# Will this change to a Trainium2 kernel pass its check?

The kernel runs 3 model parts in a row (ast, owsm, falcon3) on the 8 cores of one Trainium2 chip. It is written with Tile and Bass and kept as a source tree under src/, which a build step joins into one file. The check builds it, runs it in the instruction-level simulator with the race detector on, and compares the outputs with a reference. The source before the change passes.

## The change

~~~diff
--- a/src/ast/attend.py
+++ b/src/ast/attend.py
@@ -23,8 +23,7 @@
         done.append(s.dve.step(nc.vector.tensor_tensor(out, mixed, root, ALU.mult)))
         return done[-1]
     values = project.Values(s, l, relayed)
-    values.part(0)
-    Pipeline(s, tiles, lambda t: t % 2 == 1, part, finish).run({1: lambda: values.part(1), 2: lambda: values.part(2), 3: values.ready})
+    Pipeline(s, tiles, lambda t: t % 2 == 1, part, finish).run({0: lambda: values.part(0), 1: lambda: values.part(1), 2: lambda: values.part(2), 3: values.ready})
     arrived, free = s.exchange.scatter(f"scatter_a{l}", got(a), sent(a), "R p s b t -> s p b (R t)", [done[-1]])
     s.free.give("send", free)
     return arrived
--- a/src/ast/config.py
+++ b/src/ast/config.py
@@ -1,8 +1,8 @@
 LAYERS, D, KT, FF = 2, 768, 6, 3072
 Q, HALF = 320, 40
 Q_TILES = ((0, 107), (107, 107), (214, 106))
-LOADS = [("a0up5", "a1oB"), ("a1down3", "out1")]
-EXCHANGES = ["gather_a0a", "gather_a0b", "scatter_a0", "gather_a1a", "gather_a1b", "scatter_a1", "y0"]
+LOADS = [("a0down1", "a1up2"), ("a1down5", "out1")]
+EXCHANGES = ["scatter_a0", "gather_a1a", "gather_a1b", "scatter_a1", "y0"]
 TURN_BANKS, OUT_BANKS, BACK_BANKS, UP_BANKS, BIAS_BANK, WARM_BANK = (4, 5), (0, 1), (4, 5), (2, 3, 6, 7), 7, 6
 WARM_NORM, WARM_GATHER, WARM_SCATTER, WARM_FEED = 10, (5, 9), 6, 5
 
--- /dev/null
+++ b/src/ast/first.py
@@ -0,0 +1,114 @@
+import concourse.bass as bass
+from concourse import mybir
+from src.ast import project
+from src.ast.config import BIAS_BANK, D, HALF, KT, Q
+from src.common import norm, warm
+from src.common.arena import C, P
+from src.common.order import Loads
+ALU, ACT = mybir.AluOpType, mybir.ActivationFunctionType
+GROUPS = ((0, 1), (2, 3), (4,))
+CORES = ((0, 3), (3, 6), (6, 8))
+BANKS = ((1, 5), (6, 7), (6, 7))
+BLOCKS = ((192, 0, 0, 2), (320, 128, 4, 3))
+ROOT, SHIFT = 10, 15
+def load(s):
+    x, marks = s.ins["ast_x"][:, :].rearrange("(i p) f -> p i f", p=P), []
+    for lo, hi in ((0, 1), (1, 3), (3, 5)):
+        loads = Loads(s.tc, f"x{lo}")
+        loads.start(s.nc.sync.dma_start(out=s.a["xall"][:, lo:hi], in_=x[:, lo:hi]))
+        marks += [loads.all()] * (hi - lo)
+    return marks
+class First:
+    def __init__(self, s, landed):
+        self.s, self.nc, self.landed = s, s.nc, landed
+        self.root, self.centred, self.turned, self.ready = {}, {}, {}, {}
+        self.half = bass.ds((s.core(s.pe) % 2) * HALF, HALF)
+    def col(self, at, n=1):
+        return self.s.a["stats"][:, at:at + n]
+    def stats(self, i):
+        s, nc, v, act = self.s, self.nc, self.s.dve, self.s.act
+        v.wait(self.landed[i])
+        for h in range(2):
+            mark = v.step(nc.vector.bn_stats(s.a["small"][:, 12 * i + 6 * h:12 * i + 6 * h + 6], s.a["xall"][:, i, 384 * h:384 * h + 384]))
+        v.wait(mark)
+        act.wait(v.step(nc.vector.bn_aggr(self.col(2 * i, 2), s.a["small"][:, 12 * i:12 * i + 12])))
+        act.wait(act.step(nc.scalar.activation(self.col(ROOT + i), self.col(2 * i + 1), ACT.Ln, bias=self.col(norm.EPS))))
+        self.root[i] = act.step(nc.scalar.activation(self.col(ROOT + i), self.col(ROOT + i), ACT.Exp, scale=-0.5))
+    def centre(self, i):
+        s, nc, v, act, out, x = self.s, self.nc, self.s.dve, self.s.act, self.s.a["xhats"][:, i], self.s.a["xall"][:, i]
+        v.wait(self.root[i])
+        if i % 4 == 0:
+            self.centred[i] = v.step(nc.vector.tensor_scalar(out, x, self.col(2 * i), self.col(ROOT + i), ALU.subtract, ALU.mult))
+        else:
+            act.wait(v.step(nc.vector.tensor_scalar(self.col(SHIFT + i), self.col(2 * i), self.col(ROOT + i), -1.0, ALU.mult, ALU.mult)))
+            self.centred[i] = act.step(nc.scalar.activation(out, x, ACT.Identity, bias=self.col(SHIFT + i), scale=self.col(ROOT + i)))
+    def place(self, g, k):
+        n = 128 * len(GROUPS[g])
+        return BANKS[g][k // 3], self.s.a.bank_bf(BANKS[g][k // 3], 1024)[:, n * (k % 3):n * (k % 3) + n]
+    def turn(self, g, j):
+        s = self.s
+        s.pe.wait(self.centred[GROUPS[g][j]])
+        if j == 0:
+            s.free.take(s.pe, of=BANKS[g])
+        for k in range(KT):
+            mm = self.nc.tensor.transpose(self.place(g, k)[1][:, 128 * j:128 * j + 128], s.a["xhats"][:, GROUPS[g][j], 128 * k:128 * k + 128], s.a["ident"][:])
+        self.turned[g] = s.pe.step(mm)
+    def gains(self, g):
+        s, nc, t = self.s, self.nc, 128 * GROUPS[g][0]
+        for k in range(KT):
+            (b, ps), gain, bias = self.place(g, k), s.cols[0].col("a0g_a", k), s.cols[0].col("a0b_a", k)
+            line, out = (s.act, s.dve)[k // 3], s.a["hallk"][:, k, t:t + 128 * len(GROUPS[g])]
+            line.wait(self.turned[g], s.cols[0].ready)
+            if line is s.dve:
+                self.ready[g, k] = line.step(nc.vector.tensor_scalar(out, ps, gain, bias, ALU.mult, ALU.add))
+            else:
+                self.ready[g, k] = line.step(nc.scalar.activation(out, ps, ACT.Identity, bias=bias, scale=gain))
+            s.free.give(b, self.ready[g, k])
+    def keys_and_queries(self, g, tiles=range(KT), blocks=BLOCKS):
+        s, a, pe, w = self.s, self.s.a, self.s.pe, self.s.stream.get("a0qkv")
+        t, n, (c0, c1) = 128 * GROUPS[g][0], 128 * len(GROUPS[g]), CORES[g]
+        for k in tiles:
+            pe.wait(self.ready[g, k])
+            queries = a["hallk"][:, k, :].rearrange("p (c t) -> p c t", c=C)[:, c0:c1, self.half]
+            for klo, qlo, kb, qb in blocks:
+                if k == 0 and g != 1:
+                    s.free.take(pe, of=[kb + g // 2, *([] if g else [qb])])
+                out = a.bank(kb + t // 512, 512)[:, t % 512:t % 512 + n]
+                self.nc.tensor.matmul(out, w[:, k, klo:klo + 128], a["hallk"][:, k, t:t + n], start=k == 0 and g != 1, stop=k == KT - 1, skip_group_check=True)
+                mm = self.nc.tensor.matmul(a.bank(qb, Q)[:, HALF * c0:HALF * c1], w[:, k, qlo:qlo + 128], queries, start=k == 0 and g == 0, stop=k == KT - 1, skip_group_check=True)
+        return pe.step(mm)
+def run(s, landed, meanwhile):
+    f = First(s, landed)
+    s.pe.wait(landed[0])
+    warm.keep(s, 0, 6, s.a["xall"][:, 0])
+    for i in (0, 1):
+        f.stats(i)
+    s.cols[0].turn(s.ident, BIAS_BANK)
+    for i in (0, 1):
+        f.centre(i)
+        f.turn(0, i)
+    f.stats(2)
+    f.gains(0)
+    f.stats(3)
+    for i in (2, 3):
+        f.centre(i)
+    f.keys_and_queries(0)
+    biases, row = project.biases(s, 0)
+    for j in (0, 1):
+        f.turn(1, j)
+    f.stats(4)
+    f.gains(1)
+    f.centre(4)
+    f.keys_and_queries(1, range(3))
+    f.turn(2, 0)
+    f.keys_and_queries(1, range(3, KT))
+    f.gains(2)
+    meanwhile()
+    marks = []
+    for block in range(2):
+        done = f.keys_and_queries(2, blocks=BLOCKS[block:block + 1])
+        kb = BLOCKS[block][2]
+        keys = s.a.psum[:, kb:kb + 2, :].rearrange("p b f -> p (b f)")[:, 0:640].rearrange("p (i c) -> p i c", i=1)
+        marks.append(project.evacuate(s, block, keys, (done, done), biases))
+    return marks, [row]
+
--- a/src/ast/layer.py
+++ b/src/ast/layer.py
@@ -1,12 +1,15 @@
-from src.ast import attend, feed, norm, output, project
+from src.ast import attend, feed, first, norm, output, project
 from src.ast.config import LOADS
 def run(s, l, x, halves, others, each):
-    got = norm.attention(s, l, x, halves)
-    others[0]()
-    folded, biases = project.prepare(s, l)
-    s.stream.allow(LOADS[l][0], s.pe.last())
-    ready = project.keys_and_queries(s, l, got, folded, biases)
-    arrived = attend.run(s, l, ready, project.relay(s, got))
+    if l == 0:
+        ready, relayed = first.run(s, halves, others[0])
+    else:
+        got = norm.attention(s, l, x, halves)
+        others[0]()
+        folded, biases = project.prepare(s, l)
+        s.stream.allow(LOADS[l][0], s.pe.last())
+        ready, relayed = project.keys_and_queries(s, l, got, folded, biases), project.relay(s, got)
+    arrived = attend.run(s, l, ready, relayed)
     s.stream.allow(LOADS[l][1], s.exchange.left(f"scatter_a{l}"))
     others[1]()
     out = output.run(s, l, arrived)
--- a/src/ast/project.py
+++ b/src/ast/project.py
@@ -7,12 +7,15 @@
 QA, QB, KA, KB = range(4)
 COLUMNS = {QA: ("q", 0), QB: ("q", 128), KA: ("k", 0), KB: ("k", 128)}
 PART = {"q": 0, "k": 192, "v": 384}
+def biases(s, l):
+    _, columns = fold.bias_columns(s, BIAS_BANK, 0, [(f"a{l}b_{n}", lo, [], []) for n, lo in COLUMNS.values()], [s.qrows.ready()])
+    return columns, fold.value_row(s, BIAS_BANK, f"a{l}b_v", 192, [], [])[1]
 def prepare(s, l):
     w = s.stream.get(f"a{l}qkv", s.pe, s.dve)
     norm_bias = [s.cols[0].col16(f"a{l}b_a", k) for k in range(KT)]
     columns = [(f"a{l}b_{n}", lo, [w[:, k, PART[n] + lo:PART[n] + lo + 128] for k in range(KT)], norm_bias) for n, lo in COLUMNS.values()]
     _, biases = fold.bias_columns(s, BIAS_BANK, 0, columns, [s.qrows.ready(), s.cols[0].ready])
-    used, row = fold.value_row(s, BIAS_BANK, f"a{l}b_v", [w[:, k, 384:576] for k in range(KT)], norm_bias)
+    used, row = fold.value_row(s, BIAS_BANK, f"a{l}b_v", 192, [w[:, k, 384:576] for k in range(KT)], norm_bias)
     s.pe.wait(row)
     return fold.gains(s, w, w, [s.cols[0].col(f"a{l}g_a", k) for k in range(KT)], [used]), biases
 def bias(s, c, rows=slice(0, 128)):
@@ -36,22 +39,21 @@
                 mm = nc.tensor.matmul(a.bank(b, Q), w[:, k, lo:lo + 128], rhs(k), start=k == 0, stop=k == KT - 1)
             if h:
                 done[b] = pe.step(mm)
-    marks = []
-    for block, c, kb, qb in ((0, KA, (0, 1), 2), (1, KB, (4, 5), 3)):
-        n = (128, 64)[block]
-        s.act.wait(done[kb[1]], biases)
-        out = a["kt"][0:n, block, :].rearrange("p (i c) -> p i c", i=2)
-        copied = s.act.step(nc.scalar.activation(out, a.bank(kb[0], Q, 2)[0:n], ACT.Identity, bias=bias(s, c, slice(0, n))))
-        for b in kb:
-            s.free.give(b, copied)
-        s.dve.wait(done[qb], biases)
-        for h in range(2 - block):
-            rows = slice(64 * h, 64 * h + 64)
-            out = a["qt"][rows, block, Q * h:Q * h + Q]
-            mark = s.dve.step(nc.vector.tensor_scalar(out, a.bank(qb, Q)[rows], bias(s, (QA, QB)[block], rows), 0.125, ALU.add, ALU.mult))
-        marks.append((copied, mark))
-        s.free.give(qb, mark)
-    return marks
+    return [evacuate(s, i, a.bank(4 * i, Q, 2), (done[4 * i + 1], done[2 + i]), biases) for i in range(2)]
+def evacuate(s, block, keys, done, biases):
+    nc, a, n, (kb, qb) = s.nc, s.a, (128, 64)[block], ((0, 2), (4, 3))[block]
+    s.act.wait(done[0], biases)
+    out = a["kt"][0:n, block, :].rearrange("p (i c) -> p i c", i=keys.shape[1])
+    copied = s.act.step(nc.scalar.activation(out, keys[0:n], ACT.Identity, bias=bias(s, (KA, KB)[block], slice(0, n))))
+    for b in (kb, kb + 1):
+        s.free.give(b, copied)
+    s.dve.wait(done[1], biases)
+    for h in range(2 - block):
+        rows = slice(64 * h, 64 * h + 64)
+        out = a["qt"][rows, block, Q * h:Q * h + Q]
+        mark = s.dve.step(nc.vector.tensor_scalar(out, a.bank(qb, Q)[rows], bias(s, (QA, QB)[block], rows), 0.125, ALU.add, ALU.mult))
+    s.free.give(qb, mark)
+    return copied, mark
 def relay(s, got):
     nc, a = s.nc, s.a
     for h in range(2):
@@ -59,14 +61,14 @@
         for i in range(2):
             src = a["hall"][:, 4 * i:4 * i + 4].rearrange("p c (k t) -> p k c t", k=KT)[:, 3 * h:3 * h + 3]
             mark = s.pool.step(nc.gpsimd.tensor_copy(a["hallk"][:, 3 * h:3 * h + 3].rearrange("p k (c t) -> p k c t", c=C)[:, :, 4 * i:4 * i + 4], src))
-    return mark
+    return [mark]
 class Values:
     def __init__(self, s, l, relayed):
         self.s, self.l, self.relayed, self.marks = s, l, relayed, []
     def part(self, i):
         s, nc, a, pe = self.s, self.s.nc, self.s.a, self.s.pe
         b, n, w = (6, 7, 6)[i], (2, 2, 1)[i], s.stream.get(f"a{self.l}qkv")
-        pe.wait(self.relayed)
+        pe.wait(*self.relayed)
         s.free.take(pe, of=[b])
         for j in range(n):
             t, out = 128 * (2 * i + j), a.bank(b, 384)[:, 192 * j:192 * j + 192]
--- a/src/common/arena.py
+++ b/src/common/arena.py
@@ -30,7 +30,7 @@
 OVER = [
     plan([("raw", [P, 2, P], F32)], FIXED["hidt"][0]), plan([("u32", [P, 1024], F32)], FIXED["hidt"][0]), plan([("biased", [P, 2, 640], F32)], FIXED["hidt"][0]),
     plan([("mixn", [P, 672], BF)], FIXED["send"][0]), plan([("toeplitz", [P, 2, 1152], BF)], OWSM["pair"][0]), plan([("hankel", [P, 2, 1152], BF)], OWSM["mtaps"][0] + 7680),
-    plan([("stage", [P, 3, P], BF)], OWSM["gated"][0]),
+    plan([("stage", [P, 3, P], BF)], OWSM["gated"][0]), plan([("xall", [P, 5, 768], BF)], OWSM["taps"][0]), plan([("xhats", [P, 5, 768], BF)], OWSM["mtaps"][0]),
     plan([("fall", [P, C, 8 * T], BF), ("fh", [P, 16, 96], BF), ("fsilu", [P, 2, 384], F32), ("fhid", [P, 8, 96], BF)], ATTEND["hallk"][0]),
     plan([("fpart", [P, 2048], BF), ("fgot", [P, C, 256], BF), ("fres", [P, 256], BF), ("ffin", [P, 256], BF), ("fout", [P, C, 256], BF)], OWSM["taps"][0]),
 ]
--- a/src/common/fold.py
+++ b/src/common/fold.py
@@ -6,7 +6,7 @@
     s.free.take(pe, of=[bank])
     ps = s.a.bank(bank, n)
     for i, (name, lo, tiles, norm_bias) in enumerate(columns):
-        nc.tensor.matmul(ps[:, i:i + 1], s.qrows.row(name, lo, 128), s.qrows.pick(name, 1), start=True, stop=False)
+        mm = nc.tensor.matmul(ps[:, i:i + 1], s.qrows.row(name, lo, 128), s.qrows.pick(name, 1), start=True, stop=not tiles)
         for k, w in enumerate(tiles):
             mm = nc.tensor.matmul(ps[:, i:i + 1], w, norm_bias[k], start=False, stop=k == len(tiles) - 1)
     used = pe.step(mm)
@@ -14,11 +14,11 @@
     done = s.dve.step(nc.vector.tensor_copy(s.a["biases"][:, at:at + n], ps))
     s.free.give(bank, done)
     return used, done
-def value_row(s, bank, name, tiles, norm_bias):
-    nc, pe, n = s.nc, s.pe, tiles[0].shape[-1]
+def value_row(s, bank, name, n, tiles, norm_bias):
+    nc, pe = s.nc, s.pe
     s.free.take(pe, of=[bank])
     ps = s.a.bank(bank, n)
-    nc.tensor.matmul(ps, s.qrows.pick(name, 128), s.qrows.row(name, 0, n), start=True, stop=False)
+    mm = nc.tensor.matmul(ps, s.qrows.pick(name, 128), s.qrows.row(name, 0, n), start=True, stop=not tiles)
     for k, w in enumerate(tiles):
         mm = nc.tensor.matmul(ps, norm_bias[k].broadcast_to([128, 128]), w, start=False, stop=k == len(tiles) - 1)
     used = pe.step(mm)
--- a/src/common/setup.py
+++ b/src/common/setup.py
@@ -1,5 +1,8 @@
+from src.ast import config as ast_config
+from src.ast import first
 from src.ast import plan as ast_plan
 from src.common import consts, norm
+import concourse.bass as bass
 from src.common.arena import T
 from src.common.order import Loads
 from src.common.vectors import Columns, Rows
@@ -7,26 +10,31 @@
 from src.owsm import plan as owsm_plan
 def begin(s):
     nc, a, ins = s.nc, s.a, s.ins
-    x = Loads(s.tc, "x")
-    x.start(nc.sync.dma_start(out=a["y_bf"][0:T, 0:768], in_=ins["ast_x"][:, :]))
-    s.stream.allow("a0qkv")
+    landed = first.load(s)
     s.table("natural_log_exp")
     for c, eps in ((norm.EPS, 1e-5), (norm.EPS6, 1e-6)):
         s.act.wait(s.dve.step(nc.vector.memset(a["stats"][:, c:c + 1], eps)))
     s.ident = consts.identity(s)
+    s.core(s.pe)
     s.pe.wait(s.ident)
     s.cols = [Columns(s, s.act, 0, ast_plan.columns(ins), ast_plan.BIAS16)]
     s.qrows = Rows(s, "qrows", s.sp, ast_plan.projection_rows(ins) + owsm_plan.projection_rows(ins), consts.fill(s, s.dve, "qrows"))
-    s.rows = Rows(s, "rows", s.sp, ast_plan.rows(ins) + owsm_plan.rows(ins), consts.fill(s, s.pool, "rows"))
-    return x.all()
+    s.stream.allow("a0qkv")
+    zeroed = consts.fill(s, s.pool, "rows")
+    s.filled = [consts.fill(s, s.pool, n) for n in ("qt", "kt", "send", "vrow")][-1]
+    s.rows = Rows(s, "rows", s.sp, ast_plan.rows(ins) + owsm_plan.rows(ins), zeroed)
+    s.stream.allow(ast_config.LOADS[0][0])
+    return landed
 def rest(s):
     nc, a, ins = s.nc, s.a, s.ins
-    s.act.step(nc.scalar.copy(a["x"][0:T, 0:768], a["y_bf"][0:T, 0:768]))
-    s.cols[0].turn(s.ident, 0)
-    s.dve.wait(*[consts.fill(s, s.pool, n) for n in ("qt", "kt", "send", "vrow")][-1:])
-    s.act.wait(s.pool.last())
+    x = Loads(s.tc, "own")
+    x.start(nc.sync.dma_start(out=a["y_bf"][0:T, 0:768], in_=ins["ast_x"][bass.ds(s.core(s.sp) * T, T), :]))
+    s.pool.wait(x.all())
+    s.own = s.pool.step(nc.gpsimd.tensor_copy(a["x"][0:T, 0:768], a["y_bf"][0:T, 0:768]))
+    s.free.give("y_bf", s.own)
+    s.dve.wait(s.filled)
+    s.act.wait(s.filled)
     s.flip = consts.flip(s)
-    for line in (s.pe, s.pool, s.sp):
-        s.core(line)
-    s.cols += [Columns(s, s.act, 1, owsm_plan.columns(ins) + owsm_plan.taps(ins), owsm_plan.BIAS16, 16), Columns(s, s.act, 2, owsm_plan.merge_taps(ins) + falcon_plan.columns(ins))]
+    s.core(s.pool)
+    s.cols += [Columns(s, s.sp, 1, owsm_plan.columns(ins) + owsm_plan.taps(ins), owsm_plan.BIAS16, 16), Columns(s, s.sp, 2, owsm_plan.merge_taps(ins) + falcon_plan.columns(ins))]
 
--- a/src/common/warm.py
+++ b/src/common/warm.py
@@ -1,7 +1,8 @@
-def keep(s, bank, n):
+def keep(s, bank, n, rows=None):
     s.free.take(s.pe, of=[bank])
-    s.pe.wait(s.qrows.ready())
-    rows = s.a["qrows"]
+    if rows is None:
+        s.pe.wait(s.qrows.ready())
+        rows = s.a["qrows"]
     for _ in range(n):
         mm = s.nc.tensor.matmul(s.a.bank(bank, 512), rows[:, 0:128], rows[:, 0:512], start=True, stop=True)
     s.pe.step(mm)
--- a/src/main.py
+++ b/src/main.py
@@ -1,7 +1,7 @@
 from src import schedule
 ALL, QUAD = ("core_a", "core_b", "hbm"), ("core_a", "core_b")
 def input_shard_spec():
-    spec = {"ast_x": (ALL, None), "owsm_pos_bias": (ALL, None)}
+    spec = {"owsm_pos_bias": (ALL, None)}
     for n in "qkv":
         spec |= {f"ast_w_{n}": (None, None, QUAD), f"ast_b_{n}": (None, QUAD), f"owsm_w_{n}": (None, ALL), f"owsm_b_{n}": (ALL,)}
     return spec | {"falcon3_w_gate": (None, ALL), "falcon3_w_up": (None, ALL), "falcon3_w_down": (ALL, None)}
--- a/src/owsm/project.py
+++ b/src/owsm/project.py
@@ -8,7 +8,7 @@
     nc, v, w = s.nc, s.dve, s.stream.get("oqkv", s.pe, s.dve)
     norm_bias = [s.cols[1].col16("b_a", k) for k in range(KT)]
     _, biases = fold.bias_columns(s, BIAS_BANK, 0, [(f"b_{n}", 0, [w[:, i, k, :] for k in range(KT)], norm_bias) for i, n in enumerate("qk")], [])
-    used, row = fold.value_row(s, BIAS_BANK, "b_v", [w[:, V, k, :] for k in range(KT)], norm_bias)
+    used, row = fold.value_row(s, BIAS_BANK, "b_v", 128, [w[:, V, k, :] for k in range(KT)], norm_bias)
     s.pe.wait(row)
     by_tile = w[:].rearrange("p n k f -> p k n f")
     v.wait(fold.gains(s, by_tile, by_tile, [s.cols[1].col("g_a", k) for k in range(KT)], [used]))
--- a/src/schedule.py
+++ b/src/schedule.py
@@ -35,10 +35,10 @@
         s = self.s
         s.nc.sync.dma_start(out=out[:, :], in_=self.rows[:, :], max_dma_last_dim=512, cond=s.core(s.sp) == 0)
 def ast(s):
-    x, loaded = s.a["y_bf"], setup.begin(s)
-    halves = [(loaded, ast_norm.stats(s, x)(b, loaded)) for b in range(2)]
+    x, halves = s.a["x"], setup.begin(s)
     clean, made, hankel = [], [], []
     def columns():
+        s.dve.wait(s.own)
         for i, c in enumerate(s.cols[1:]):
             c.turn(s.ident, ast_config.TURN_BANKS[i])
         clean.append(edges.clear(s))
@@ -55,7 +55,6 @@
         others = [bias if l else first, nothing if l else columns, lambda: diagonals(l)]
         each = owsm_norm.stats(s) if l == ast_config.LAYERS - 1 else ast_norm.stats(s, s.a["x"])
         halves = ast_layer.run(s, l, x, halves, others, each)
-        x = s.a["x"]
     return halves, made[-1], clean[0]
 def run(tc, ins, outs):
     s = State(tc, ins, outs)
~~~

## Review

The diff puts xall over OWSM["taps"] and xhats over OWSM["mtaps"] in src/common/arena.py. Where do those offsets lie, which other tiles share the bytes, and how are banks defined?

~~~text
$ cat -n src/common/arena.py | sed -n '1,75p'
1	from concourse import mybir
2	BF, F32 = mybir.dt.bfloat16, mybir.dt.float32
3	BASE, END = 16512, 229344
4	P, T, C = 128, 80, 8
5	def size(shape, dtype):
6	    n = 1
7	    for d in shape[1:]:
8	        n *= d
9	    return -(-n * (2 if dtype == BF else 4) // 32) * 32
10	def plan(entries, at):
11	    out = {}
12	    for name, shape, dtype in entries:
13	        out[name] = (at, shape, dtype)
14	        at += size(shape, dtype)
15	    return out, at
16	FIXED, AT = plan([
17	    ("ident", [P, P], BF), ("flip", [P, P], BF), ("cols", [P, 384], F32), ("cols16", [P, 32], BF), ("rows", [P, 1024], BF), ("qrows", [P, 640], BF),
18	    ("stats", [P, 64], F32), ("small", [P, 64], F32), ("roots", [P, 16], BF), ("rootb", [P, 2, 320], BF), ("biases", [P, 16], F32), ("x", [P, 1024], F32), ("y_bf", [P, 1024], BF),
19	    ("xhat", [P, 1024], BF), ("xmine", [P, 8 * T], BF), ("hmine", [P, 8, T], BF), ("yt", [P, 8, T], BF), ("hall", [P, C, 6 * T], BF), ("send", [P, 672], BF),
20	    ("recv", [P, C * 84], BF), ("vrow", [P, 192], BF), ("hidt", [P, 24, T], BF), ("spare", [P, 640], BF),
21	], BASE)
22	ATTEND, ATTEND_END = plan([
23	    ("hallk", [P, 6, C * T], BF), ("qt", [P, 2, 640], BF), ("kt", [P, 2, 640], BF), ("v", [P, 5, 192], BF), ("prob", [P, 3, 640], BF), ("probt", [P, 2, 5, P], BF),
24	], AT)
25	OWSM, OWSM_END = plan([
26	    ("hloc", [P, 8, T], BF), ("aext", [P, 8, 82], BF), ("uext", [P, 8, 86], BF), ("edge", [P, 2, 40], BF), ("edges", [P, 10, 2, 40], BF),
27	    ("valid", [P, 96], BF), ("pick", [P, 2, 96], BF), ("gated", [P, 8, 82], BF), ("pair", [P, 16, 82], BF), ("merged", [P, 16, T], BF),
28	    ("taps", [P, 40, P], BF), ("mtaps", [P, 48, P], BF),
29	], ATTEND_END)
30	OVER = [
31	    plan([("raw", [P, 2, P], F32)], FIXED["hidt"][0]), plan([("u32", [P, 1024], F32)], FIXED["hidt"][0]), plan([("biased", [P, 2, 640], F32)], FIXED["hidt"][0]),
32	    plan([("mixn", [P, 672], BF)], FIXED["send"][0]), plan([("toeplitz", [P, 2, 1152], BF)], OWSM["pair"][0]), plan([("hankel", [P, 2, 1152], BF)], OWSM["mtaps"][0] + 7680),
33	    plan([("stage", [P, 3, P], BF)], OWSM["gated"][0]),
34	    plan([("fall", [P, C, 8 * T], BF), ("fh", [P, 16, 96], BF), ("fsilu", [P, 2, 384], F32), ("fhid", [P, 8, 96], BF)], ATTEND["hallk"][0]),
35	    plan([("fpart", [P, 2048], BF), ("fgot", [P, C, 256], BF), ("fres", [P, 256], BF), ("ffin", [P, 256], BF), ("fout", [P, C, 256], BF)], OWSM["taps"][0]),
36	]
37	RING = OWSM_END
38	PLAN = FIXED | ATTEND | OWSM
39	for over, _ in OVER:
40	    PLAN = PLAN | over
41	assert FIXED["hidt"][0] + size([P, 1280], F32) <= AT and OVER[-2][1] <= ATTEND_END and OVER[-1][1] <= OWSM_END
42	class Arena:
43	    def __init__(self, tc):
44	        self.nc = tc.nc
45	        self.slab = self.nc.alloc_sbuf_tensor("arena", [P, (END - self.nc.sbuf_base) // 2 - 64], BF)
46	        self.psum = self.nc.alloc_psum_tensor("banks", [P, 8, 512], F32)
47	        self.t = {name: self.nc.alloc_sbuf_tensor_at(name, shape, dtype, offset=at) for name, (at, shape, dtype) in PLAN.items()}
48	        self.touched = {}
49	    def __getitem__(self, name):
50	        return self.touch(self.t[name])
51	    def touch(self, tensor):
52	        return self.touched.setdefault(tensor.name, tensor)
53	    def bank(self, b, width, n=1):
54	        return self.psum[:, b:b + n, 0:width] if n > 1 else self.psum[:, b, 0:width]
55	    def bank_bf(self, b, width):
56	        return self.psum[:, b, 0:width // 2].bitcast(BF)
~~~

Lines 28 to 34 show that xall (7680 bytes) fits inside taps (10240), and that xhats ends exactly where hankel starts, at mtaps plus 7680. When taps and mtaps are first filled is open. From the schedule.py hunk, what runs as first, columns and diagonals, and in which order against the first layer?

~~~text
$ cat -n src/schedule.py | sed -n '1,80p'
1	from src.ast import config as ast_config
2	from src.ast import layer as ast_layer
3	from src.ast import norm as ast_norm
4	from src.ast import plan as ast_plan
5	from src.common import setup
6	from src.common.arena import BF, T
7	from src.common.exchange import CORES, Exchange
8	from src.common.section import section
9	from src.common.state import State
10	from src.common.stream import Stream
11	from src.falcon3 import config as falcon_config
12	from src.falcon3 import down, hidden
13	from src.falcon3 import norm as falcon_norm
14	from src.falcon3 import plan as falcon_plan
15	from src.owsm import config as owsm_config
16	from src.owsm import edges
17	from src.owsm import layer as owsm_layer
18	from src.owsm import norm as owsm_norm
19	from src.owsm import plan as owsm_plan
20	from src.owsm import positions
21	from src.owsm import taps
22	class Result:
23	    def __init__(self, s, name, width):
24	        self.s, self.name, self.width = s, name, width
25	        self.rows, self.home = s.nc.dram_tensor(name, [640, width], BF, addr_space="Shared"), s.tc.alloc_semaphore(name + "_home")
26	    def send(self, after):
27	        self.got, gone = self.s.exchange.gather(self.name, self.rows[:, :], self.s.a["y_bf"][0:T, 0:self.width], "R t d -> S (R t) d", after)
28	        self.s.free.give("y_bf", gone)
29	    def arrive(self):
30	        self.s.pool.wait(self.got)
31	        self.s.nc.gpsimd.drain().then_inc(self.home, 1)
32	    def done(self):
33	        return self.home, 1, [self.rows[:, :]]
34	    def store(self, out):
35	        s = self.s
36	        s.nc.sync.dma_start(out=out[:, :], in_=self.rows[:, :], max_dma_last_dim=512, cond=s.core(s.sp) == 0)
37	def ast(s):
38	    x, loaded = s.a["y_bf"], setup.begin(s)
39	    halves = [(loaded, ast_norm.stats(s, x)(b, loaded)) for b in range(2)]
40	    clean, made, hankel = [], [], []
41	    def columns():
42	        for i, c in enumerate(s.cols[1:]):
43	            c.turn(s.ident, ast_config.TURN_BANKS[i])
44	        clean.append(edges.clear(s))
45	    def first():
46	        setup.rest(s)
47	        hankel.append(positions.load(s))
48	    def diagonals(l):
49	        made.append(taps.build(s, l, ast_config.LAYERS))
50	    def bias():
51	        s.toeplitz = positions.flip(s, hankel[0])
52	    def nothing():
53	        pass
54	    for l in range(ast_config.LAYERS):
55	        others = [bias if l else first, nothing if l else columns, lambda: diagonals(l)]
56	        each = owsm_norm.stats(s) if l == ast_config.LAYERS - 1 else ast_norm.stats(s, s.a["x"])
57	        halves = ast_layer.run(s, l, x, halves, others, each)
58	        x = s.a["x"]
59	    return halves, made[-1], clean[0]
60	def run(tc, ins, outs):
61	    s = State(tc, ins, outs)
62	    nc, a = s.nc, s.a
63	    y0, y1 = Result(s, "y0", 768), Result(s, "y1", 1024)
64	    names = ast_config.EXCHANGES + owsm_config.EXCHANGES + falcon_config.EXCHANGES
65	    shared = [a[n][:] for n in ("hall", "recv", "edges", "fall", "fgot", "fout")] + [y0.rows[:, :], y1.rows[:, :]]
66	    with nc.allow_low_precision("bf16 matmul operands"), tc.collective(replica_groups=CORES, shared_outs=shared, sems=2 * len(names)) as handle:
67	        s.exchange = Exchange(s, handle, names)
68	        pieces = ast_plan.pieces(ins) + owsm_plan.pieces(ins) + falcon_plan.pieces(ins)
69	        s.stream = Stream(tc, s.sp, s.pe, a.touch, pieces)
70	        with section(s, "layers", [y0.done()]):
71	            halves, made, clean = ast(s)
72	            mark = owsm_layer.branches(s, *owsm_layer.attention(s, halves, clean, y0), made)
73	            got = falcon_norm.send(s, mark)
74	        y0.store(outs[0])
75	        with section(s, "falcon", [y1.done()]):
76	            hid = hidden.run(s, falcon_norm.gain(s, got), lambda mark: y1.send([mark]))
77	            res = down.residual(s, y1.rows, y1.got)
78	            y1.arrive()
79	            got = down.run(s, hid)
80	        y1.store(outs[1])
~~~

Lines 41 to 57, with the layer.py hunk, show that first runs setup.rest and positions.load inside layer 0, columns after attend, and taps.build in the third slot; tap contents are not shown yet. From the warm hunk, how do Line.wait, Line.step, free.take and free.give work?

~~~text
$ cat -n src/common/order.py | sed -n '1,80p'
1	class Line:
2	    def __init__(self, tc, eng, name):
3	        self.eng, self.sem, self.n, self.seen = eng, tc.alloc_semaphore(name), 0, {}
4	    def step(self, inst):
5	        inst.then_inc(self.sem, 1)
6	        self.n += 1
7	        return self, self.n
8	    def last(self):
9	        return self, self.n
10	    def wait(self, *marks):
11	        for by, n in marks:
12	            if n > self.seen.get(by, 0):
13	                self.eng.wait_ge(by.sem, n)
14	                self.seen[by] = n
15	class Loads:
16	    def __init__(self, tc, name):
17	        self.sem, self.n = tc.alloc_semaphore(name), 0
18	    def start(self, dma):
19	        dma.then_inc(self.sem, 16)
20	        self.n += 16
21	    def all(self):
22	        return self, self.n
23	class Arrival:
24	    def __init__(self, handle):
25	        self.handle, self.sem, self.n = handle, handle.sem, 0
26	    def add(self, n):
27	        self.n += n
28	        return self, self.n
29	class Credits:
30	    def __init__(self):
31	        self.users = {}
32	    def take(self, *lines, of):
33	        for name in of:
34	            marks = self.users.pop(name, ())
35	            for line in lines:
36	                line.wait(*marks)
37	    def give(self, name, *marks):
38	        self.users[name] = [*self.users.get(name, ()), *marks]
~~~

Lines 10 to 14 show that wait skips marks already seen by that engine and lines 31 to 38 that take pops the users of a name. The setup.py hunk keeps only s.filled from four pool fills and drops s.act.wait(s.pool.last()). Which engine does each constant write on, and which mark does consts.fill return?

~~~text
$ cat -n src/common/consts.py | sed -n '1,60p'
1	from concourse import mybir
2	from src.common.arena import P
3	ALU = mybir.AluOpType
4	def _diagonal(s, out, pattern, base, ones):
5	    nc, a, v, g = s.nc, s.a, s.dve, s.pool
6	    g.wait(ones)
7	    v.wait(g.step(nc.gpsimd.affine_select(out=a["raw"][:, 1, :], in_=a["raw"][:, 0, :], pattern=pattern, compare_op=ALU.is_equal, fill=0.0, base=base, channel_multiplier=1)))
8	    return v.step(nc.vector.tensor_copy(a[out][:], a["raw"][:, 1, :]))
9	def identity(s):
10	    return _diagonal(s, "ident", [[-1, P]], 0, s.dve.step(s.nc.vector.memset(s.a["raw"][:, 0, :], 1.0)))
11	def flip(s):
12	    return _diagonal(s, "flip", [[1, P]], 1 - P, s.dve.last())
13	def fill(s, line, name, value=0.0):
14	    engine = s.nc.vector if line is s.dve else s.nc.gpsimd
15	    return line.step(engine.memset(s.a[name][:], value))
~~~

Line 15 shows consts.fill steps the named line, and lines 5 to 12 that raw is written on DVE and the Pool and read back by DVE, with flip ordered by dve.last(). From the LOADS hunk and s.stream.allow/get: how does Stream order ring slots, queue pieces, and hand weights to PE, including get without lines in first.py?

~~~text
$ cat -n src/common/stream.py | sed -n '1,80p'
1	from src.common import arena
2	from src.common.order import Loads
3	LANES, SHORT = 3, 2048
4	class Piece:
5	    def __init__(self, name, shape, parts, late=False):
6	        self.name, self.shape, self.parts, self.late = name, shape, parts, late
7	        self.bytes = arena.size(shape, arena.BF)
8	def by_rows(name, src):
9	    k = src.shape[0] // 128
10	    return Piece(name, [128, k, src.shape[1]], [((slice(None), j), src[128 * j:128 * j + 128, :]) for j in range(k)])
11	class Stream:
12	    def __init__(self, tc, sp, pe, touch, pieces):
13	        self.nc, self.sp, self.pe, self.touch, self.pieces = tc.nc, sp, pe, touch, pieces
14	        self.lanes = [Loads(tc, f"lane{i}") for i in range(LANES)]
15	        self.index = {p.name: i for i, p in enumerate(pieces)}
16	        self.next, self.limit, self.gates, self.marks, self.used, self.tile, self.landed = 0, 0, {}, {}, [], {}, {}
17	        at, live = arena.RING, []
18	        for i, p in enumerate(pieces):
19	            if at + p.bytes > arena.END:
20	                at = arena.RING
21	            p.at, at = at, at + p.bytes
22	            p.need = max((j + 1 for j, q in live if q.at < p.at + p.bytes and p.at < q.at + q.bytes), default=0)
23	            live = [(j, q) for j, q in live if j >= p.need] + [(i, p)]
24	    def allow(self, last, *marks):
25	        self.gates[self.limit] = marks
26	        self.limit = self.index[last] + 1
27	        self.run()
28	    def run(self):
29	        while self.next < self.limit and self.pieces[self.next].need <= len(self.used):
30	            p, lane = self.pieces[self.next], self.lanes[self.next % LANES]
31	            self.sp.wait(lane.all(), *self.gates.pop(self.next, ()), *self.used[p.need - 1:p.need] if p.need else ())
32	            t = self.tile[p.name] = self.touch(self.nc.alloc_sbuf_tensor_at("w_" + p.name, p.shape, arena.BF, offset=p.at))
33	            for where, src in p.parts:
34	                lane.start(self.nc.sync.dma_start(out=t[where], in_=src, max_dma_last_dim=SHORT))
35	            self.landed[p.name] = lane.all()
36	            self.next += 1
37	    def get(self, name, *lines):
38	        for line in lines or (self.pe,):
39	            line.wait(self.landed[name])
40	        return self.touch(self.tile[name])
41	    def done(self, name, mark):
42	        last = self.index[name]
43	        for i in range(len(self.used), last + 1):
44	            if i == last or not self.pieces[i].late:
45	                self.marks.setdefault(i, mark)
46	        while len(self.used) in self.marks:
47	            self.used.append(max([self.marks[len(self.used)], *self.used[-1:]], key=lambda m: m[1]))
48	        self.run()
~~~

Lines 24 to 40 show SP waits per lane, gate and used piece, in program order, and get makes PE wait alone by default. The diff now calls project.biases, hence fold.value_row, before meanwhile() reaches s.dve.wait(s.filled), whose last Pool fill is vrow. Which tile does value_row write, on which engine, after which waits?

~~~text
$ cat -n src/common/fold.py | sed -n '1,50p'
1	from concourse import mybir
2	ALU = mybir.AluOpType
3	def bias_columns(s, bank, at, columns, after):
4	    nc, pe, n = s.nc, s.pe, len(columns)
5	    pe.wait(*after)
6	    s.free.take(pe, of=[bank])
7	    ps = s.a.bank(bank, n)
8	    for i, (name, lo, tiles, norm_bias) in enumerate(columns):
9	        nc.tensor.matmul(ps[:, i:i + 1], s.qrows.row(name, lo, 128), s.qrows.pick(name, 1), start=True, stop=False)
10	        for k, w in enumerate(tiles):
11	            mm = nc.tensor.matmul(ps[:, i:i + 1], w, norm_bias[k], start=False, stop=k == len(tiles) - 1)
12	    used = pe.step(mm)
13	    s.dve.wait(used)
14	    done = s.dve.step(nc.vector.tensor_copy(s.a["biases"][:, at:at + n], ps))
15	    s.free.give(bank, done)
16	    return used, done
17	def value_row(s, bank, name, tiles, norm_bias):
18	    nc, pe, n = s.nc, s.pe, tiles[0].shape[-1]
19	    s.free.take(pe, of=[bank])
20	    ps = s.a.bank(bank, n)
21	    nc.tensor.matmul(ps, s.qrows.pick(name, 128), s.qrows.row(name, 0, n), start=True, stop=False)
22	    for k, w in enumerate(tiles):
23	        mm = nc.tensor.matmul(ps, norm_bias[k].broadcast_to([128, 128]), w, start=False, stop=k == len(tiles) - 1)
24	    used = pe.step(mm)
25	    s.dve.wait(used)
26	    done = s.dve.step(nc.vector.tensor_copy(s.a["vrow"][0:1, 0:n], ps[0:1]))
27	    s.free.give(bank, done)
28	    return used, done
29	def gains(s, out, w, columns, after):
30	    v = s.dve
31	    v.wait(*after)
32	    for k, c in enumerate(columns):
33	        mark = v.step(s.nc.vector.tensor_scalar(out[:, k], w[:, k], c, None, ALU.mult))
34	    return mark
~~~

Lines 24 to 27 show DVE writing row 0 of vrow after waiting for one PE mark alone, so nothing there orders it behind the Pool's vrow memset. From the setup.py hunk, which builds Columns and Rows around those fills: does Rows.ready, Columns.ready or Columns.turn carry a wait on Pool into PE or DVE?

~~~text
$ cat -n src/common/vectors.py | sed -n '1,75p'
1	from src.common.arena import P
2	from src.common.order import Loads
3	class Rows:
4	    def __init__(self, s, tile, line, table, zeroed):
5	        self.s, self.name, self.where, self.loads = s, tile, {}, Loads(s.tc, tile)
6	        line.wait(zeroed)
7	        for r, names, n, src, at in table:
8	            for i, name in enumerate(names):
9	                self.where[name] = (r + i * n, at)
10	            self.loads.start(line.eng.dma_start(out=self.tile()[r:r + n * len(names), at:at + src.shape[-1]], in_=src))
11	    def tile(self):
12	        return self.s.a[self.name]
13	    def ready(self):
14	        return self.loads.all()
15	    def row(self, name, lo, n):
16	        at = self.where[name][1] + lo % 1024
17	        assert at + n <= self.tile().shape[-1]
18	        return self.tile()[:, at:at + n]
19	    def pick(self, name, n, lo=0):
20	        r = self.where[name][0] + lo // 1024
21	        one = self.s.a["ident"][:, r:r + 1]
22	        return one if n == 1 else one.broadcast_to([P, n])
23	class Columns:
24	    def __init__(self, s, line, block, table, also16=(), at16=0):
25	        self.s, self.where, self.block, self.loads, self.at16 = s, {}, block, Loads(s.tc, f"cols{block}"), at16
26	        self.rows = 0
27	        for names, src in table:
28	            k = src.shape[0]
29	            for i, name in enumerate(names):
30	                self.where[name] = 128 * block + self.rows + i * (k // len(names))
31	            self.loads.start(line.eng.dma_start(out=s.a["stage"][self.rows:self.rows + k, block, :], in_=src))
32	            self.rows += k
33	        assert self.rows <= P
34	        self.first16, self.n16 = (self.where[also16[0]], also16[1]) if also16 else (0, 0)
35	    def turn(self, ident, bank):
36	        s, n = self.s, self.rows
37	        out = s.a.bank_bf(bank, P)[:, 0:n]
38	        s.pe.wait(ident, self.loads.all())
39	        s.free.take(s.pe, of=[bank])
40	        s.dve.wait(s.pe.step(s.nc.tensor.transpose(out, s.a["stage"][0:n, self.block, :], s.a["ident"][0:n, 0:n])))
41	        at = slice(128 * self.block, 128 * self.block + n)
42	        self.ready = s.dve.step(s.nc.vector.tensor_copy(s.a["cols"][:, at], out))
43	        if self.n16:
44	            lo = self.first16 - 128 * self.block
45	            self.ready = s.dve.step(s.nc.vector.tensor_copy(s.a["cols16"][:, self.at16:self.at16 + self.n16], out[:, lo:lo + self.n16]))
46	        s.free.give(bank, self.ready)
47	    def col(self, name, k):
48	        at = self.where[name] + k
49	        return self.s.a["cols"][:, at:at + 1]
50	    def col16(self, name, k):
51	        at = self.where[name] + k - self.first16 + self.at16
52	        return self.s.a["cols16"][:, at:at + 1]
~~~

Lines 14, 38 and 40 show that Rows.ready returns a DMA count and that Columns.turn waits for ident, its own load and PE, so neither waits for the later fills. The value_row write in fold.py line 26 stays open. Where in src is vrow, s.pool or a consts.fill mark used, so that a wait on Pool could reach DVE or PE earlier?

~~~text
$ grep -rnE 'vrow|s\.pool|consts\.fill|self\.pool|nc\.gpsimd' src
src/schedule.py:30:        self.s.pool.wait(self.got)
src/schedule.py:31:        self.s.nc.gpsimd.drain().then_inc(self.home, 1)
src/common/section.py:7:        lines = (s.pe, s.act, s.dve, s.pool)
src/common/arena.py:20:    ("recv", [P, C * 84], BF), ("vrow", [P, 192], BF), ("hidt", [P, 24, T], BF), ("spare", [P, 640], BF),
src/common/setup.py:19:    s.qrows = Rows(s, "qrows", s.sp, ast_plan.projection_rows(ins) + owsm_plan.projection_rows(ins), consts.fill(s, s.dve, "qrows"))
src/common/setup.py:20:    s.rows = Rows(s, "rows", s.sp, ast_plan.rows(ins) + owsm_plan.rows(ins), consts.fill(s, s.pool, "rows"))
src/common/setup.py:26:    s.dve.wait(*[consts.fill(s, s.pool, n) for n in ("qt", "kt", "send", "vrow")][-1:])
src/common/setup.py:27:    s.act.wait(s.pool.last())
src/common/setup.py:29:    for line in (s.pe, s.pool, s.sp):
src/common/state.py:8:        engines = {"pe": nc.tensor, "act": nc.scalar, "dve": nc.vector, "pool": nc.gpsimd, "sp": nc.sync}
src/common/state.py:9:        self.pe, self.act, self.dve, self.pool, self.sp = (Line(tc, e, n) for n, e in engines.items())
src/common/consts.py:5:    nc, a, v, g = s.nc, s.a, s.dve, s.pool
src/common/consts.py:7:    v.wait(g.step(nc.gpsimd.affine_select(out=a["raw"][:, 1, :], in_=a["raw"][:, 0, :], pattern=pattern, compare_op=ALU.is_equal, fill=0.0, base=base, channel_multiplier=1)))
src/common/consts.py:14:    engine = s.nc.vector if line is s.dve else s.nc.gpsimd
src/common/fold.py:26:    done = s.dve.step(nc.vector.tensor_copy(s.a["vrow"][0:1, 0:n], ps[0:1]))
src/common/exchange.py:10:        self.s.pool.wait(*after)
src/common/exchange.py:12:        return got.add(inc), sent.add(nc.gpsimd.remote_dma_broadcast_local_sem_inc)
src/common/exchange.py:20:        self.s.pool.wait(*[(e, e.n) for e in (*self.sent.values(), *self.got.values()) if e.n])
src/owsm/norm.py:47:    s.pool.wait(*after)
src/owsm/norm.py:48:    s.pool.step(nc.gpsimd.tensor_copy(a["x"][0:T, 0:768], a["y_bf"][0:T, 0:768]))
src/owsm/norm.py:49:    return s.pool.step(nc.gpsimd.tensor_copy(a["x"][0:T, 768:1024], a["y_bf"][0:T, 0:256]))
src/owsm/edges.py:8:    nc, g = s.nc, s.pool
src/owsm/edges.py:9:    g.step(nc.gpsimd.memset(s.a["edges"][:], 0.0))
src/owsm/edges.py:10:    g.step(nc.gpsimd.memset(s.a["valid"][:], 1.0))
src/owsm/edges.py:11:    return g.step(nc.gpsimd.memset(s.a["edge"][:], 1.0))
src/owsm/edges.py:13:    nc, a, g = s.nc, s.a, s.pool
src/owsm/edges.py:17:        g.step(nc.gpsimd.tensor_copy(e[:, :, 0:EDGE], a["uext"][:, :, u:u + EDGE]))
src/owsm/edges.py:18:        mark = g.step(nc.gpsimd.tensor_copy(e[:, :, EDGE:EDGE + 1], a["aext"][:, :, t:t + 1]))
src/owsm/edges.py:21:    nc, a, g = s.nc, s.a, s.pool
src/owsm/edges.py:26:        g.step(nc.gpsimd.tensor_copy(a["uext"][:, :, u:u + EDGE], e[:, :, 0:EDGE]))
src/owsm/edges.py:27:        g.step(nc.gpsimd.tensor_copy(a["aext"][:, :, t:t + 1], e[:, :, EDGE:EDGE + 1]))
src/owsm/edges.py:28:        mark = g.step(nc.gpsimd.tensor_copy(a["valid"][:, t:t + 1], slot[:, 0, FLAG:FLAG + 1]))
src/owsm/edges.py:31:        mark = g.step(nc.gpsimd.tensor_scalar(a["pick"][:, i, 0:WIN], a["valid"][:, 0:WIN], s.rows.pick(name, 1), None, ALU.mult))
src/owsm/project.py:17:    g = s.pool
src/owsm/project.py:19:    g.step(s.nc.gpsimd.memset(s.a["mixn"][:], 0.0))
src/owsm/project.py:22:        g.step(s.nc.gpsimd.memset(s.a["qt"][64 - 64 * h:128 - 64 * h, h, :], 0.0))
src/owsm/project.py:53:        s.pool.wait(got[h])
src/owsm/project.py:56:            mark = s.pool.step(nc.gpsimd.tensor_copy(a["hallk"][:, 3 * h:3 * h + 3].rearrange("p k (c t) -> p k c t", c=C)[:, :, 4 * i:4 * i + 4], src))
src/owsm/project.py:68:            nc.tensor.matmul(out, a["ident"][:, 0:1].broadcast_to([128, 128]), a["vrow"][:, 0:128], start=True, stop=False)
src/ast/project.py:58:        s.pool.wait(got[h])
(42 lines in all)
~~~

The list shows Pool marks of these fills waited for in setup.rest alone and fold.py line 26 as the DVE writer of vrow; it was cut at 40 of 42 lines. No wait for these fills has been seen on first.py's route before meanwhile(). How does the simulator's race detector judge two writes, by happens-before or by the simulated times?

~~~text
$ grep -rnE '[Rr]ace[_ ]?([Dd]etect|[Cc]ondition|[Cc]heck)|vector.?clock|happens.?before' lib/concourse
(library or docs, not printed)
~~~

The grep named race_detector.pyi, with RaceDetector at line 112 and a sender clock at line 75, which did not yet show how writes are judged. Does its text say that two writes to one place without a chain of waits are reported, whatever their simulated times?

~~~text
$ cat -n lib/concourse/race_detector.pyi | sed -n '1,75p'
(library or docs, not printed)
~~~

In the src grep, the section wrapper around layers lists Pool at line 7. Does section.py join the engines inside the section, or at its two ends?

~~~text
$ cat -n src/common/section.py | sed -n '1,40p'
1	from contextlib import contextmanager
2	@contextmanager
3	def section(s, name, others=()):
4	    end, done, s.a.touched = s.tc.alloc_semaphore("end_" + name.replace(" ", "_")), {}, {}
5	    with s.tc.tile_critical(name=name.replace(" ", "_"), done=done):
6	        yield
7	        lines = (s.pe, s.act, s.dve, s.pool)
8	        for line in lines:
9	            line.eng.drain().then_inc(end, 1)
10	        for sem, value, tensors in others:
11	            done[(sem, value)] = list(tensors)
12	        done[(end, len(lines))] = [t[:] for t in (*s.a.touched.values(), s.a.psum)]
~~~

Lines 5 to 12 of section.py drain PE, ACT, DVE and Pool only after the body, so section.py puts no join inside layer 0; the part of race_detector.pyi that was read gives no rule for two writes in SBUF. From s.core(s.pe) in the setup.py hunk: does State.core or State.table wait on Pool?

~~~text
$ cat -n src/common/state.py | sed -n '1,40p'
1	from src.common.arena import Arena
2	from src.common.order import Credits, Line
3	class State:
4	    def __init__(self, tc, ins, outs):
5	        self.tc, self.nc, self.ins, self.outs = tc, tc.nc, ins, outs
6	        self.a, self.free = Arena(tc), Credits()
7	        nc = tc.nc
8	        engines = {"pe": nc.tensor, "act": nc.scalar, "dve": nc.vector, "pool": nc.gpsimd, "sp": nc.sync}
9	        self.pe, self.act, self.dve, self.pool, self.sp = (Line(tc, e, n) for n, e in engines.items())
10	        self.pid = {}
11	        self.rows = self.cols = self.stream = self.exchange = None
12	    def core(self, line):
13	        if line not in self.pid:
14	            self.pid[line] = line.eng.partition_id()
15	        return self.pid[line]
16	    def table(self, name):
17	        self.nc.scalar.preload_act_table_set(name + "_and_others")
~~~

Lines 12 to 17 of state.py answer that State.core and State.table contain no wait on Pool. So the DVE write of vrow in fold.py line 26 has no seen order behind the Pool memset of vrow. What does the check report for the changed kernel?

## Verdict

1. The change runs layer 0 through first.py and calls project.biases before meanwhile(), which is first() (schedule.py lines 45-47), hence setup.rest. The Pool fills of qt, kt, send and vrow move to setup.begin; s.dve.wait(s.filled) stays in rest.
2. Before, layer.py ran others[0]() and so rest (setup.py line 26: DVE waits for the vrow memset) ahead of project.prepare and its value_row.
3. Now fold.value_row writes vrow[0:1, 0:192] on DVE (fold.py line 26) after waiting only for PE. consts.fill (lines 13-15) memsets the whole of vrow on Pool. Both touch row 0.
4. Indirect order: identity's Pool mark (consts.py line 7) precedes these fills on Pool. Of the Pool fills in begin, SP waits for zeroed alone, the rows fill, which precedes vrow's. Rows.ready and Columns.turn (vectors.py lines 14, 38-40), State.core, and first.py carry no wait for s.filled; section.py drains only at its end. No chain was found, so the two writes are unordered. The detector's SBUF rule was not read; it likely reports this whatever the times.
5. evacuate's qt and kt writes follow meanwhile(), hence the DVE and ACT waits: closed.
6. xall fits in taps and xhats ends where hankel begins (arena.py): closed for hankel; the order against taps.build was not read and stays open.
7. Stream gates, exchange counts and PSUM start flags stay open and weigh less. The vrow race decides.

Forecast: data race.

## The check

~~~text
tile_stack_ast_owsm_falcon3.py: 45 modules, 1627 lines
E   concourse.bass_interp.WorkerRaceCondition: Worker process crashed during simulation: 1 (exit code 1), 2 (exit code 1), 3 (exit code 1), 4 (exit code 1), 5 (exit code 1), 6 (exit code 1), 7 (exit code 1), 8 (exit code 1)
E   Worker 1 raised bass_rust.RaceCondition: Single-core race (core 0)
E   WRITE(timed_kernel/vrow_114) without proper synchronization with prior op WRITE(timed_kernel/vrow_114) which is Pool instruction #11, but this WRITE is only synchronized with Pool instructions through #6.
E   Prior Instruction I-194 :  PL Memset out=[dt.bfloat16@timed_kernel/vrow_114_set:[[192, 128], [1, 192]]] mode=Const constant=0  update:S[pool]++1 layer=timed_kernel
E   Current Instruction I-369 : DVE TensorCopy wait:S[pe]>=7 out=[dt.bfloat16@timed_kernel/vrow_114_set:[[192, 1], [1, 192]]] in=[dt.float32@banks_set+3584:[[4096, 1], [1, 192]]]  update:S[dve]++1 layer=timed_kernel
E   Prior WRITE AP: PhysicalAccessPattern(ap=[[192, 128], [1, 192]], offset=0, dtype=dt.bfloat16, dynamic_ap_info=None, memref='timed_kernel/vrow_114', memsetref='timed_kernel/vrow_114_set', shape_register=None, bass_ap=None)
E   Current WRITE AP: PhysicalAccessPattern(ap=[[192, 1], [1, 192]], offset=0, dtype=dt.bfloat16, dynamic_ap_info=None, memref='timed_kernel/vrow_114', memsetref='timed_kernel/vrow_114_set', shape_register=None, bass_ap=None)
E   Shadow view of prior WRITE:50
E   Shadow view of current WRITE:192
E   Prior Instruction Traceback:
E     File "test_sim_stack_ast_owsm_falcon3.py", line 1161, in test_tile_stack_ast_owsm_falcon3
E       _rtest()
E     File "test_sim_stack_ast_owsm_falcon3.py", line 867, in test_tile_stack_ast_owsm_falcon3
E       _ret = tile_stack_ast_owsm_falcon3_kernel(tc, ins, outs)
E     File "src/main.py:9, in tile_stack_ast_owsm_falcon3_kernel
E       schedule__run(tc, ins, outs)
E     File "src/schedule.py:70, in schedule__run
E       halves, made, clean = schedule__ast(s)
E     File "src/schedule.py:38, in schedule__ast
E       x, halves = s.a["x"], common_setup__begin(s)
E     File "src/common/setup.py:24, in common_setup__begin
E       s.filled = [common_consts__fill(s, s.pool, n) for n in ("qt", "kt", "send", "vrow")][-1]
E     File "src/common/consts.py:15, in common_consts__fill
E       return line.step(engine.memset(s.a[name][:], value))
E   Current Instruction Traceback:
E     File "test_sim_stack_ast_owsm_falcon3.py", line 1161, in test_tile_stack_ast_owsm_falcon3
E       _rtest()
E     File "test_sim_stack_ast_owsm_falcon3.py", line 867, in test_tile_stack_ast_owsm_falcon3
E       _ret = tile_stack_ast_owsm_falcon3_kernel(tc, ins, outs)
E     File "src/main.py:9, in tile_stack_ast_owsm_falcon3_kernel
E       schedule__run(tc, ins, outs)
E     File "src/schedule.py:70, in schedule__run
E       halves, made, clean = schedule__ast(s)
E     File "src/schedule.py:57, in schedule__ast
E       halves = ast_layer__run(s, l, x, halves, others, each)
E     File "src/ast/layer.py:5, in ast_layer__run
E       ready, relayed = ast_first__run(s, halves, others[0])
E     File "src/ast/first.py:96, in ast_first__run
E       biases, row = ast_project__biases(s, 0)
E     File "src/ast/project.py:12, in ast_project__biases
...
E     File "src/common/fold.py:26, in common_fold__value_row
E       done = s.dve.step(nc.vector.tensor_copy(s.a["vrow"][0:1, 0:n], ps[0:1]))
E   caused by RuntimeError: in instruction I-369: OpDebugInfo(OpDebugInfoData { op_name: None, tensorizer_id: None, filename: Some("tile_stack_ast_owsm_falcon3.py"), lineno: Some(331), bass_funcname: Some("common_fold__value_row"), kernel_name: Some("test_tile_stack_ast_owsm_falcon3:timed_kernel"), 
E   (The other workers' errors are in this exception's `raised`, and on stderr.)
1 failed
~~~

## Finding the cause

The check reports a race on vrow: Pool's memset is instruction 11 and the DVE copy in fold.py line 26 is ordered behind Pool only through 6, as the trace argued. This patch puts the wait for s.filled ahead of project.biases in first.py. Does the kernel then pass?

The message names two writes of vrow: the Pool memset from src/common/setup.py line 24 (consts.fill, consts.py line 15), Pool instruction 11, and the DVE tensor_copy of fold.value_row (src/common/fold.py line 26), which waits for PE step 7 alone and is synchronized with Pool only through instruction 6. The change set it off at src/ast/first.py line 96: project.biases(s, 0) runs before meanwhile(), while s.dve.wait(s.filled) stands in setup.rest, which meanwhile() calls. Before the change, layer.py ran others[0]() and so setup.rest ahead of project.prepare, and DVE had waited for the vrow fill before value_row wrote. Without that order the memset could clear row 0 after the bias was stored.

~~~diff
--- a/src/ast/first.py
+++ b/src/ast/first.py
@@ -93,6 +93,7 @@
     for i in (2, 3):
         f.centre(i)
     f.keys_and_queries(0)
+    s.dve.wait(s.filled)
     biases, row = project.biases(s, 0)
     for j in (0, 1):
         f.turn(1, j)
~~~

The kernel likely passes: DVE now waits for the last Pool fill before value_row writes vrow, and the fills were issued in setup.begin with no Pool wait on later work seen ahead of them. The reuse of taps and mtaps by xall and xhats was not traced and remains the main risk.

~~~text
tile_stack_ast_owsm_falcon3.py: 45 modules, 1628 lines
Relative error of output 0 in the simulator: 4.371e-03
Relative error of output 1 in the simulator: 5.430e-03
Relative error of output 2 in the simulator: 6.230e-03
1 passed
~~~

## Why

The change made src/ast/first.py call project.biases, and through it fold.value_row, before meanwhile() reached setup.rest, where s.dve.wait(s.filled) stands. The DVE copy into row 0 of vrow (src/common/fold.py line 26) then carried a wait for PE step 7 alone, while setup.begin had the Pool memset the whole of vrow. The check raised RaceCondition on these two writes: the memset is Pool instruction 11, and the copy was synchronized with Pool only through 6. With s.dve.wait(s.filled) placed ahead of project.biases and nothing else edited, the check passed, which bears out the missing wait as the cause.

In these runs, the vrow copy failed where it came before DVE's wait for the Pool fill of vrow, and held where that wait came first, in setup.rest before the change and in first.py after the patch.

Read before the verdict: src/common/arena.py:1-75, src/schedule.py:1-80, src/common/order.py:1-80, src/common/consts.py:1-60, src/common/stream.py:1-80, src/common/fold.py:1-50, src/common/vectors.py:1-75, lib/concourse/race_detector.pyi:1-75, src/common/section.py:1-40, src/common/state.py:1-40.
